# Will this change to a Trainium2 kernel pass its check?

The kernel runs 3 model parts in a row (gptneo, yuan, nllbd) on the 8 cores of one Trainium2 chip. It is written with Tile and Bass and kept as a source tree under src/, which a build step joins into one file. The check builds it, runs it in the instruction-level simulator with the race detector on, and compares the outputs with a reference. The source before the change passes.

## The change

~~~diff
--- a/src/nllbd/finish.py
+++ b/src/nllbd/finish.py
@@ -12,5 +12,6 @@
 def out(k):
     for c, x in enumerate(banks(k)):
         y = k.sb("y2")[:, 4 * c:4 * c + 4, :].rearrange("p r f -> p (r f)")
-        k.dve.mark(k.nc.vector.tensor_tensor(out=k.sb("n_out")[:, c * 512:c * 512 + 512], in0=x, in1=y, op=OP.add))
+        p = k.dve.mark(k.nc.vector.tensor_tensor(out=k.sb(f"n_out{c}")[:], in0=x, in1=y, op=OP.add))
+        k.ends(p, f"n_out{c}")
 
--- a/src/nllbd/loads.py
+++ b/src/nllbd/loads.py
@@ -10,14 +10,15 @@
 def _whole(k, name, v, n):
     w = k.ins["nllbd_" + v].rearrange("(k p) n -> p k n", p=128)
     return [k.stream.load(name, w[:, t, :], lambda x: x[:, t, :]) for t in range(n)]
-def first(k, after):
+def memory(k, after):
     k.sp.wait(*after)
     _whole(k, "n_mem", "mem", MEM_TILES)
-    _tiled(k, ("ck", "cv", "q", "k", "v"))
-    _line(k, "n_bo", "o")
+    _tiled(k, ("ck", "cv"))
 def self_weights(k, after):
-    k.sp.wait(*after)
+    qkv = _tiled(k, ("q", "k", "v"), after)
+    line = _line(k, "n_bo", "o")
     _whole(k, "n_wo", "w_o", TILES)
+    return qkv, line
 def cross_weights(k, after):
     q, = _tiled(k, ("cq",), after)
     line = _line(k, "n_bco", "co")
--- a/src/nllbd/plan.py
+++ b/src/nllbd/plan.py
@@ -7,6 +7,6 @@
                ("n_kp", [128, 2, 128], BF), ("n_vp", [128, 2, 128], BF))
     arena.plan("flow", 0, ("n_xn", [128, 1024], BF), ("n_h", [128, 8, 128], BF), ("n_q", [128, 128], BF), ("n_e", [128, 2, 384], F32), ("n_p", [128, 2, 384], BF),
                ("n_pt", [128, 6, 128], BF), ("n_mt", [128, 128], BF), ("n_hid", [128, 4, 128], BF), ("n_part", [128, 8, 128], BF), ("n_ys", [128, 128], BF),
-               ("n_out", [128, 1024], BF), ("n_y1", [128, 2048], BF), ("n_stat", [128, 32], F32))
+               ("n_out0", [128, 512], BF), ("n_out1", [128, 512], BF), ("n_y1", [128, 2048], BF), ("n_stat", [128, 32], F32))
     arena.plan("mail", 16 * KB, ("mixa", [128, 8, 128], BF), ("mixc", [128, 8, 128], BF), ("parts1", [128, 8, 128], BF), ("y2", [128, 8, 128], BF))
 
--- a/src/nllbd/self_in.py
+++ b/src/nllbd/self_in.py
@@ -4,12 +4,13 @@
 def query(k, source, name, ready):
     k.dve.wait(ready)
     return k.dve.mark(k.nc.vector.tensor_scalar(out=k.sb("n_q")[:], in0=source, scalar1=bias(k, name), scalar2=SCALE, op0=OP.add, op1=OP.mult))
-def run(k, tiles):
+def run(k, tiles, landed):
     nc, pe, act, h = k.nc, k.pe, k.act, k.sb("n_h")
     banks = [k.bank(b)[:, 0:128] for b in QKV_BANKS]
     done = []
     for i, n in enumerate("qkv"):
         w = k.sb("n_w" + n)
+        pe.wait(landed[i])
         for t in range(TILES):
             pe.wait(tiles[t])
             a, b = (h, w) if n == "v" else (w, h)
--- a/src/schedule.py
+++ b/src/schedule.py
@@ -59,6 +59,7 @@
             if c % 4 == 3:
                 kept += scores.keep(k, c // 4, scored, cleared)
         landed = [y_loads.cache(k, "v", c, (turned[c][1],)) for c in range(CHUNKS)]
+        n_loads.memory(k, (projected, scored))
         normed, diag = soften.rows(k, kept, new)
         weights = soften.columns(k, normed, cleared)
         values.begin(k, v, diag)
@@ -75,31 +76,31 @@
         out.run(k, 0)
     x.gather(k.arena.peek("y1")[0:64], k.arena.peek("y_ys0")[:])
     with k.stage("yuan_out"):
-        come = out.run(k, 1)
-        n_loads.first(k, (come,))
+        memory_turned = memory.turned(k)
+        out.run(k, 1)
         residual.begin(k)
-        warm.run(k, WARM_BANK, 20)
+        memory.projected(k, memory_turned)
     x.gather(k.arena.peek("y1")[64:128], k.arena.peek("y_ys1")[:])
     with k.stage("nllbd_self"):
         ready = residual.add_first(k)
-        n_loads.self_weights(k, ready[:1])
-        finish.yuan(k)
+        qkv, line = n_loads.self_weights(k, ready[:1])
         tiles = rows.normed(k, residual.banks(k), "a", ready)
         self_mix.mask(k)
-        self_mix.run(k, *self_in.run(k, tiles))
-        residual.add_bias(k, "n_bo")
+        self_mix.run(k, *self_in.run(k, tiles, qkv))
+        residual.add_bias(k, "n_bo", line)
+        warm.run(k, WARM_BANK, 24)
     x.gather(k.arena.peek("mixa")[:], k.arena.peek("n_mt")[:])
-    with k.stage("nllbd_memory"):
-        memory.projected(k, memory.turned(k))
     with k.stage("nllbd_cross"):
         come, ready = residual.add_projected(k, "mixa", "n_wo")
         q, line = n_loads.cross_weights(k, (come,))
         tiles = rows.normed(k, residual.banks(k), "c", ready)
         cross.run(k, tiles, q)
         residual.add_bias(k, "n_bco", line)
-        warm.run(k, CQ_BANK, 16)
+        warm.run(k, CQ_BANK, 24)
     nc.sync.dma_start(out=outs[0][:, :], in_=k.arena.peek("y0")[:])
     x.gather(k.arena.peek("mixc")[:], k.arena.peek("n_mt")[:])
+    with k.stage("yuan_rows"):
+        finish.yuan(k)
     with k.stage("nllbd_mlp"):
         come, ready = residual.add_projected(k, "mixc", "n_wco")
         w_up, w_down = n_loads.mlp_weights(k, (come,))
@@ -113,5 +114,6 @@
     x.gather(k.arena.peek("y2")[:], k.arena.peek("n_ys")[:])
     with k.stage("nllbd_out"):
         finish.out(k)
-    nc.sync.dma_start(out=outs[2][:, :], in_=k.arena.peek("n_out")[:])
+    for c, engine in enumerate((nc.sync, nc.scalar)):
+        engine.dma_start(out=outs[2][:, c * 512:c * 512 + 512], in_=k.arena.peek(f"n_out{c}")[:])
 
~~~

## Review

The diff moves n_loads.memory, memory.turned, memory.projected and finish.yuan to other stages in src/schedule.py. Which stages, gathers and tiles surround these hunks before the change, and what stands ahead of the moved calls?

~~~text
$ cat -n src/schedule.py | sed -n '38,117p'
38	    with k.stage("gptneo_sum"):
39	        reduce.run(k)
40	    x.gather_rows(k.arena.peek("y0")[:], k.arena.peek("g_ys")[:])
41	    with k.stage("yuan"):
42	        landed = [y_loads.cache(k, "k", c, ()) for c in range(CHUNKS)]
43	        y_loads.out_weights(k)
44	        free, turned = {}, []
45	        for c in range(AHEAD):
46	            turned.append(keys.turn_chunk(k, c, landed[c], free))
47	        tiles, root = y_norm.run(k)
48	        qk, v, projected = project.run(k, tiles, root)
49	        qt, new = rope.run(k, qk)
50	        k.pool.wait(projected)
51	        k.pool.mark(nc.gpsimd.memset(k.sb("y_spad")[:], 0.0))
52	        cleared = k.pool.mark(nc.gpsimd.memset(k.sb("y_blk")[:], 0.0))
53	        memory.clear(k)
54	        kept = []
55	        for c in range(CHUNKS):
56	            if c + AHEAD < CHUNKS:
57	                turned.append(keys.turn_chunk(k, c + AHEAD, landed[c + AHEAD], free))
58	            scored = scores.chunk(k, c, turned[c][0], qt)
59	            if c % 4 == 3:
60	                kept += scores.keep(k, c // 4, scored, cleared)
61	        landed = [y_loads.cache(k, "v", c, (turned[c][1],)) for c in range(CHUNKS)]
62	        normed, diag = soften.rows(k, kept, new)
63	        weights = soften.columns(k, normed, cleared)
64	        values.begin(k, v, diag)
65	        for c in range(4):
66	            mixed = values.chunk(k, c, landed[c], weights)
67	        values.finish(k, 0, mixed)
68	    x.gather(k.arena.peek("mix0")[:], k.arena.peek("y_mt0")[:])
69	    with k.stage("yuan_late"):
70	        for c in range(4, CHUNKS):
71	            mixed = values.chunk(k, c, landed[c], weights)
72	        values.finish(k, 1, mixed)
73	    x.gather(k.arena.peek("mix1")[:], k.arena.peek("y_mt1")[:])
74	    with k.stage("yuan_out_early"):
75	        out.run(k, 0)
76	    x.gather(k.arena.peek("y1")[0:64], k.arena.peek("y_ys0")[:])
77	    with k.stage("yuan_out"):
78	        come = out.run(k, 1)
79	        n_loads.first(k, (come,))
80	        residual.begin(k)
81	        warm.run(k, WARM_BANK, 20)
82	    x.gather(k.arena.peek("y1")[64:128], k.arena.peek("y_ys1")[:])
83	    with k.stage("nllbd_self"):
84	        ready = residual.add_first(k)
85	        n_loads.self_weights(k, ready[:1])
86	        finish.yuan(k)
87	        tiles = rows.normed(k, residual.banks(k), "a", ready)
88	        self_mix.mask(k)
89	        self_mix.run(k, *self_in.run(k, tiles))
90	        residual.add_bias(k, "n_bo")
91	    x.gather(k.arena.peek("mixa")[:], k.arena.peek("n_mt")[:])
92	    with k.stage("nllbd_memory"):
93	        memory.projected(k, memory.turned(k))
94	    with k.stage("nllbd_cross"):
95	        come, ready = residual.add_projected(k, "mixa", "n_wo")
96	        q, line = n_loads.cross_weights(k, (come,))
97	        tiles = rows.normed(k, residual.banks(k), "c", ready)
98	        cross.run(k, tiles, q)
99	        residual.add_bias(k, "n_bco", line)
100	        warm.run(k, CQ_BANK, 16)
101	    nc.sync.dma_start(out=outs[0][:, :], in_=k.arena.peek("y0")[:])
102	    x.gather(k.arena.peek("mixc")[:], k.arena.peek("n_mt")[:])
103	    with k.stage("nllbd_mlp"):
104	        come, ready = residual.add_projected(k, "mixc", "n_wco")
105	        w_up, w_down = n_loads.mlp_weights(k, (come,))
106	        tiles = rows.normed(k, residual.banks(k), "m", ready)
107	        mlp.down(k, mlp.up(k, tiles, w_up), w_down)
108	        warm.run(k, UP_BANKS[0], 16)
109	    nc.sync.dma_start(out=outs[1][:, :], in_=k.arena.peek("n_y1")[:])
110	    x.swap(k.arena.peek("parts1")[:], k.arena.peek("n_part")[:])
111	    with k.stage("nllbd_sum"):
112	        finish.add_up(k)
113	    x.gather(k.arena.peek("y2")[:], k.arena.peek("n_ys")[:])
114	    with k.stage("nllbd_out"):
115	        finish.out(k)
116	    nc.sync.dma_start(out=outs[2][:, :], in_=k.arena.peek("n_out")[:])
~~~

Lines 41-81 show that the memory loads leave the stage yuan_out, where they waited on out.run, for the stage yuan after line 61, after the scores. The lines did not show offsets. The hazards so far are bytes that the early loads may share with live yuan tiles, and banks for memory.turned in yuan_out. Where is every arena plan placed, for the diff's n_ tiles and the yuan tiles?

~~~text
$ grep -rnE 'arena\.(plan|region|place|alias|area)|\("y_|\("n_|KB' src
src/gptneo/plan.py:3:    arena.plan("flow", 0, ("g_up", [128, 16, 1024], BF), ("g_down", [128, 8, 2048], BF))
src/gptneo/plan.py:4:    arena.plan("work", 0, ("g_x", [128, 2048], BF), ("g_xn", [128, 2048], BF), ("g_h", [128, 16, 128], BF))
src/gptneo/plan.py:5:    arena.plan("work", 12 * 1024, ("g_stat", [128, 28], F32))
src/gptneo/plan.py:6:    arena.plan("work", 4 * 1024, ("g_part", [128, 2048], BF), ("g_hid", [128, 8, 128], BF))
src/gptneo/plan.py:7:    arena.plan("work", 12 * 1024, ("g_ys", [16, 2048], BF))
src/gptneo/plan.py:8:    arena.plan("mail", 0, ("parts0", [128, 2048], BF), ("y0", [128, 2048], BF))
src/nllbd/self_in.py:6:    return k.dve.mark(k.nc.vector.tensor_scalar(out=k.sb("n_q")[:], in0=source, scalar1=bias(k, name), scalar2=SCALE, op0=OP.add, op1=OP.mult))
src/nllbd/self_in.py:8:    nc, pe, act, h = k.nc, k.pe, k.act, k.sb("n_h")
src/nllbd/self_in.py:12:        w = k.sb("n_w" + n)
src/nllbd/self_in.py:23:        kp = act.mark(nc.scalar.activation(out=k.sb("n_kp")[own, i, :], in_=banks[1][own], func=FN.Identity, bias=b[own], scale=1.0))
src/nllbd/self_in.py:27:        vp = k.dve.mark(nc.vector.tensor_copy(out=k.sb("n_vp")[:, i, own], in_=banks[2][:, own]))
src/nllbd/mixing.py:5:    nc, pt, at, points = k.nc, k.sb("n_pt"), 0, []
src/nllbd/mixing.py:21:    k.ends(k.dve.mark(nc.vector.tensor_scalar(out=k.sb("n_mt")[:], in0=out, scalar1=bias(k, name), scalar2=None, op0=OP.add)), "n_mt")
src/nllbd/self_mix.py:7:    s, e, p = k.bank(SELF_BANK)[:, 0:256], k.sb("n_e"), k.sb("n_p")
src/nllbd/self_mix.py:9:    m = k.nc.tensor.matmul(out=s, lhsT=k.sb("n_q")[:], rhs=k.sb("n_kp")[:].rearrange("p h r -> p (h r)"), start=False, stop=True)
src/nllbd/self_mix.py:13:    ready = soft.rows(k, [s[:, i * 128:i * 128 + 128] for i in range(2)], [e[:, i, 0:128] for i in range(2)], pr, k.sb("n_stat")[:, 24:28], [point],
src/nllbd/self_mix.py:15:    values = [k.sb("n_vp")[:, i, :] for i in range(2)]
src/nllbd/cross.py:6:    nc, pe, h = k.nc, k.pe, k.sb("n_h")
src/nllbd/cross.py:11:        m = nc.tensor.matmul(out=out, lhsT=k.sb("n_wcq")[:, t, :], rhs=h[:, t, :], start=t == 0, stop=t == TILES - 1)
src/nllbd/cross.py:15:    ready = [pe.mark(nc.tensor.matmul(out=s[i], lhsT=k.sb("n_q")[:], rhs=k.sb("n_ck")[:, i, :], start=True, stop=True)) for i in range(2)]
src/nllbd/cross.py:17:    e, p, cv = k.sb("n_e"), k.sb("n_p"), k.sb("n_cv")
src/nllbd/cross.py:18:    ready = soft.rows(k, s, [e[:, i, :] for i in range(2)], [p[:, i, :] for i in range(2)], k.sb("n_stat")[:, 24:28], ready)
src/nllbd/mlp.py:6:    nc, pe, h, hid, w, b = k.nc, k.pe, k.sb("n_h"), k.sb("n_hid"), k.sb("n_up"), bias(k, "nllbd_b_up")
src/nllbd/mlp.py:26:    nc, hid, w, part = k.nc, k.sb("n_hid"), k.sb("n_down"), k.sb("n_part")
src/nllbd/rows.py:6:    xn, h, stat = k.sb("n_xn"), k.sb("n_h"), k.sb("n_stat")
src/nllbd/plan.py:2:KB = 1024
src/nllbd/plan.py:4:    arena.plan("keys", 0, *((f"n_w{n}", [128, 8, 128], BF) for n in ("q", "k", "v", "cq", "ck", "cv")), ("n_wo", [128, 8, 1024], BF),
src/nllbd/plan.py:5:               ("n_wco", [128, 8, 1024], BF), ("n_up", [128, 8, 512], BF), ("n_down", [128, 4, 1024], BF), ("n_bo", [1, 1024], BF), ("n_bco", [1, 1024], BF))
src/nllbd/plan.py:6:    arena.plan("near", 0, ("n_mem", [128, 3, 1024], BF), ("n_memt", [128, 8, 384], BF), ("n_ck", [128, 2, 384], BF), ("n_cv", [128, 3, 2, 128], BF),
src/nllbd/plan.py:7:               ("n_kp", [128, 2, 128], BF), ("n_vp", [128, 2, 128], BF))
src/nllbd/plan.py:8:    arena.plan("flow", 0, ("n_xn", [128, 1024], BF), ("n_h", [128, 8, 128], BF), ("n_q", [128, 128], BF), ("n_e", [128, 2, 384], F32), ("n_p", [128, 2, 384], BF),
src/nllbd/plan.py:9:               ("n_pt", [128, 6, 128], BF), ("n_mt", [128, 128], BF), ("n_hid", [128, 4, 128], BF), ("n_part", [128, 8, 128], BF), ("n_ys", [128, 128], BF),
src/nllbd/plan.py:10:               ("n_out", [128, 1024], BF), ("n_y1", [128, 2048], BF), ("n_stat", [128, 32], F32))
src/nllbd/plan.py:11:    arena.plan("mail", 16 * KB, ("mixa", [128, 8, 128], BF), ("mixc", [128, 8, 128], BF), ("parts1", [128, 8, 128], BF), ("y2", [128, 8, 128], BF))
src/nllbd/memory.py:6:    mem, memt, points = k.sb("n_mem"), k.sb("n_memt"), []
src/nllbd/memory.py:13:    for n in ("n_ck", "n_cv", "n_kp", "n_vp"):
src/nllbd/memory.py:17:    nc, memt = k.nc, k.sb("n_memt")
src/nllbd/memory.py:21:        m = nc.tensor.matmul(out=out, lhsT=k.sb("n_wck")[:, t, :], rhs=memt[:, t, :], start=t == 0, stop=t == TILES - 1)
src/nllbd/memory.py:23:    ck, b = k.sb("n_ck"), bias(k, "nllbd_b_ck")
src/nllbd/memory.py:31:            m = nc.tensor.matmul(out=out[:, a, :], lhsT=memt[:, t, a * 128:a * 128 + 128], rhs=k.sb("n_wcv")[:, t, :],
(101 lines in all)
~~~

src/nllbd/plan.py:4-7 put n_wq to n_wcv at the head of the region keys and n_mem at the head of near. The yuan side was cut off from the list. The regions keys, near and flow lead to the yuan plan beside the gptneo plan. Which yuan tiles lie in keys and near, and at which offsets?

~~~text
$ cat -n src/yuan/plan.py | sed -n '1,40p'
1	from src.common.kinds import BF, F32
2	from src.yuan.config import CHUNKS, PAIRS
3	KB = 1024
4	def place(arena):
5	    arena.plan("flow", 0, *((f"y_kv{c}", [128, PAIRS, 512], BF) for c in range(CHUNKS)))
6	    arena.plan("keys", 0, ("y_kt", [128, 64, 4, 128], BF))
7	    arena.plan("near", 0, *((f"y_w{n}", [128, 16, 256], BF) for n in "qkvo"))
8	    arena.plan("work", 0, ("y_h", [128, 16, 128], BF), ("y_qk", [128, 4, 2, 64], F32), ("y_t1", [128, 4, 2, 64], F32), ("y_t2", [128, 4, 2, 64], F32),
9	               ("y_rot", [128, 4, 2, 64], BF), ("y_qt", [128, 64, 2, 2], BF), ("y_dg", [128, 2, 128], BF), ("y_pe", [128, 4, 2, 32], F32),
10	               ("y_pn", [128, 4, 2, 2, 32], BF), ("y_mt0", [128, 128], BF), ("y_mt1", [128, 128], BF), ("y_vnew", [128, 2, 128], BF))
11	    arena.plan("work", 0, ("y_spad", [128, 4, 128], F32), ("y_blk", [128, 4, 4, 64], BF), ("y_ys0", [64, 256], BF), ("y_ys1", [64, 256], BF))
12	    arena.plan("work", 6 * KB, ("y_sq1", [128, 1024], BF), ("y_sq2", [128, 1024], BF))
13	    arena.plan("fixed", 7 * KB - 64, ("y_stat", [128, 16], F32))
14	    arena.plan("mail", 8 * KB, ("mix0", [128, 8, 128], BF), ("mix1", [128, 8, 128], BF), ("y1", [128, 8, 256], BF))
~~~

src/yuan/plan.py:6-7 put y_kt at keys 0 (65536 bytes) and y_wq, y_wk at near 0 and 8192; n_wck starts at 8192 and n_mem takes 0 to 6144, so both early loads land on yuan tiles and rest on projected and scored. From the diff's memory.turned and memory.projected: which banks, waits and writers do they use?

~~~text
$ cat -n src/nllbd/memory.py | sed -n '1,45p'
1	from src.common import evac, turn
2	from src.common.vectors import bias
3	from src.common.kinds import FN, OP
4	from src.nllbd.config import CK_BANK, CV_BANK, MEM_BANKS, MEM_TILES, TILES
5	def turned(k):
6	    mem, memt, points = k.sb("n_mem"), k.sb("n_memt"), []
7	    for a in range(MEM_TILES):
8	        p = turn.blocks(k, MEM_BANKS[a], [mem[:, a, t::TILES] for t in range(TILES)])
9	        lane = k.act if a == 1 else k.dve
10	        points.append(evac.copy(k, lane, memt[:, :, a * 128:a * 128 + 128], k.half(MEM_BANKS[a]).rearrange("p (t r) -> p t r", t=TILES), p))
11	    return points
12	def clear(k):
13	    for n in ("n_ck", "n_cv", "n_kp", "n_vp"):
14	        p = k.pool.mark(k.nc.gpsimd.memset(k.sb(n)[:], 0.0))
15	    return p
16	def projected(k, ready):
17	    nc, memt = k.nc, k.sb("n_memt")
18	    k.pe.wait(*ready)
19	    out = k.bank(CK_BANK)[:, 0:384]
20	    for t in range(TILES):
21	        m = nc.tensor.matmul(out=out, lhsT=k.sb("n_wck")[:, t, :], rhs=memt[:, t, :], start=t == 0, stop=t == TILES - 1)
22	    p = k.pe.mark(m)
23	    ck, b = k.sb("n_ck"), bias(k, "nllbd_b_ck")
24	    k.dve.wait(p)
25	    k.dve.mark(nc.vector.tensor_scalar(out=ck[0:64, 0, :], in0=out[0:64], scalar1=b[0:64], scalar2=None, op0=OP.add))
26	    k.act.wait(p)
27	    k.act.mark(nc.scalar.activation(out=ck[64:128, 1, :], in_=out[64:128], func=FN.Identity, bias=b[64:128], scale=1.0))
28	    out = k.bank(CV_BANK)[:, 0:384].rearrange("p (a f) -> p a f", a=MEM_TILES)
29	    for a in range(MEM_TILES):
30	        for t in range(TILES):
31	            m = nc.tensor.matmul(out=out[:, a, :], lhsT=memt[:, t, a * 128:a * 128 + 128], rhs=k.sb("n_wcv")[:, t, :],
32	                                 start=a == t == 0, stop=t == TILES - 1, skip_group_check=True)
33	    k.dve.wait(k.pe.mark(m))
34	    for i in range(2):
35	        own = slice(i * 64, i * 64 + 64)
36	        k.dve.mark(nc.vector.tensor_copy(out=k.sb("n_cv")[:, :, i, own], in_=out[:, :, own]))
~~~

src/nllbd/memory.py:5-21 hold no wait on the landing of n_mem, n_wck or n_wcv; line 18 waits on the turned points. The stage edges from yuan through yuan_late and yuan_out_early to yuan_out are then what may guard the reads. From k.stage, k.stream and k.ends of the diff: where are the stage, the stream and the lane classes defined?

~~~text
$ grep -rnE 'def (stage|load|ends|mark|wait|peek|sb|plan|bank|half|gather|gather_rows|drain|blocks|copy|begin|run|open|close)\b|^class |_BANKS? ?=|_BANKS?, ' src
src/gptneo/down.py:2:from src.gptneo.config import DOWN_BANKS, HIDDEN
src/gptneo/down.py:3:def run(k, hid_ready, landed):
src/gptneo/norm.py:5:def run(k, landed, spread, ident):
src/gptneo/reduce.py:3:def run(k):
src/gptneo/config.py:5:TURN_BANKS = (2, 3)
src/gptneo/config.py:6:UP_BANKS = (0, 1)
src/gptneo/config.py:7:DOWN_BANKS = (4, 5, 6, 7)
src/gptneo/config.py:8:SUM_BANKS = (0, 1, 2, 3)
src/gptneo/up.py:3:from src.gptneo.config import HIDDEN, TILES, UP_BANKS, UP_CHUNK
src/gptneo/up.py:4:def run(k, h_ready, landed):
src/nllbd/self_in.py:3:from src.nllbd.config import QKV_BANKS, SCALE, TILES
src/nllbd/self_in.py:7:def run(k, tiles):
src/nllbd/mixing.py:4:def run(k, groups, ready, values_ready, turn_banks, mix_bank, name):
src/nllbd/self_mix.py:3:from src.nllbd.config import QKV_BANKS, SELF_BANK, SELF_MIX, SELF_TURN
src/nllbd/self_mix.py:6:def run(k, q, kp, vp):
src/nllbd/cross.py:3:from src.nllbd.config import CQ_BANK, CROSS_BANKS, CROSS_MIX, CROSS_TURN, MEM_TILES, TILES
src/nllbd/cross.py:5:def run(k, tiles, landed):
src/nllbd/cross.py:16:    warm.run(k, CQ_BANK, 10)
src/nllbd/config.py:5:ROW_BANKS = (0, 1)
src/nllbd/config.py:6:TURN_BANKS = (2, 3)
src/nllbd/config.py:7:MEM_BANKS = (4, 5, 6)
src/nllbd/config.py:8:CK_BANK, CV_BANK = 7, 4
src/nllbd/config.py:9:QKV_BANKS = (4, 5, 6)
src/nllbd/config.py:10:SELF_BANK, SELF_TURN, SELF_MIX = 7, 2, 3
src/nllbd/config.py:11:CQ_BANK, CROSS_BANKS, CROSS_TURN, CROSS_MIX = 6, (4, 5), (2, 3), 7
src/nllbd/config.py:12:WARM_BANK = 7
src/nllbd/config.py:13:UP_BANKS, DOWN_BANKS, SUM_BANK = (4, 5), (6, 7), 4
src/nllbd/mlp.py:4:from src.nllbd.config import DOWN_BANKS, HIDDEN, TILES, UP_BANKS
src/nllbd/rows.py:4:from src.nllbd.config import TILES, TURN_BANKS, WARM_BANK
src/nllbd/rows.py:9:    warm.run(k, WARM_BANK, 16)
src/nllbd/rows.py:13:    warm.run(k, WARM_BANK, 5)
src/nllbd/memory.py:4:from src.nllbd.config import CK_BANK, CV_BANK, MEM_BANKS, MEM_TILES, TILES
src/nllbd/residual.py:1:from src.nllbd.config import ROW_BANKS, TILES
src/nllbd/residual.py:4:def begin(k):
src/schedule.py:6:from src.nllbd.config import CQ_BANK, UP_BANKS, WARM_BANK
src/schedule.py:13:def run(tc, ins, outs, stack):
src/schedule.py:81:        warm.run(k, WARM_BANK, 20)
src/schedule.py:100:        warm.run(k, CQ_BANK, 16)
src/common/turn.py:2:def blocks(k, bank, sources):
src/common/warm.py:1:def run(k, bank, n):
(79 lines in all)
~~~

src/nllbd/config.py:5-12 set MEM_BANKS to 4, 5, 6, CK_BANK and WARM_BANK to 7, and CV_BANK to 4. The list was cut inside src/common, after warm.py:1, and shows nothing of src/yuan; the stage, stream and lanes likely lie in the part not shown. What do their definitions show?

~~~text
$ grep -rnE 'def |^class |tile_critical|release|wait_ge|then_inc|sem_clear|_BANKS? ?=|^[A-Z_, ]+ = |add_instruction|critical|\.tile\(|alloc' src/common
src/common/sums.py:1:def add_parts(k, out, box, n, others):
src/common/soft.py:2:def rows(k, scores, e, out, stat, ready, shared=None):
src/common/turn.py:2:def blocks(k, bank, sources):
src/common/turn.py:7:def scaled_dve(k, bank, out, gain, bias, ready):
src/common/turn.py:13:def scaled_act(k, bank, out, gain, bias, ready):
src/common/norm.py:2:def moments(k, pieces, stat, ready):
src/common/norm.py:10:def inverse_root(k, out, value, eps, ready, scale=1.0):
src/common/norm.py:16:def centred(k, out, x, stat, ready):
src/common/norm.py:19:def centred_halves(k, outs, pieces, stat, ready, eps):
src/common/warm.py:1:def run(k, bank, n):
src/common/arena.py:3:KB = 1024
src/common/arena.py:4:REGIONS = {
src/common/arena.py:12:WIDTH = {BF: 2, F32: 4}
src/common/arena.py:13:class Arena:
src/common/arena.py:14:    def __init__(self, nc, stack):
src/common/arena.py:21:    def plan(self, region, at, *rows):
src/common/arena.py:28:            self.tensors[name] = self.nc.alloc_sbuf_tensor_at(name, shape, dtype, offset=self.start[region] + at)
src/common/arena.py:30:    def peek(self, name):
src/common/arena.py:32:    def __getitem__(self, name):
src/common/banks.py:2:class Banks:
src/common/banks.py:3:    def __init__(self, nc):
src/common/banks.py:4:        self.banks = [nc.alloc_psum_tensor(f"bank{i}", [128, 512], F32) for i in range(8)]
src/common/banks.py:6:    def floats(self, i):
src/common/banks.py:9:    def halves(self, i):
src/common/stream.py:2:RING = 12
src/common/stream.py:3:class Stream:
src/common/stream.py:4:    def __init__(self, k):
src/common/stream.py:6:        self.sems = [k.tc.alloc_semaphore(f"load{i}") for i in range(RING)]
src/common/stream.py:10:    def restart(self):
src/common/stream.py:12:    def load(self, name, source, part=None, after=(), run=None):
src/common/stream.py:20:        k.nc.sync.dma_start(out=part(tensor) if part else tensor[:], in_=source, max_dma_last_dim=run).then_inc(sem, 16)
src/common/stream.py:25:    def group(self, label, engine, loads):
src/common/stream.py:27:        sem = self.groups[label] = k.tc.alloc_semaphore(label)
src/common/stream.py:30:            engine.dma_start(out=part(t), in_=source).then_inc(sem, 16)
src/common/kinds.py:2:BF = mybir.dt.bfloat16
src/common/kinds.py:4:OP = mybir.AluOpType
src/common/kinds.py:5:FN = mybir.ActivationFunctionType
src/common/kinds.py:6:AX = mybir.AxisListType
src/common/kinds.py:7:CORES = list(range(8))
src/common/kinds.py:8:EVERY = [CORES]
(82 lines in all)
~~~

The list shows src/common/stream.py with a ring of 12 semaphores, a restart at line 10 and DMA increments of 16 at line 20; the stage itself was not among the lines shown, and the yuan banks were not in it. How does a load choose and reuse a ring semaphore, and what does restart do, now that nllbd_memory loads join the ring in the stage yuan?

~~~text
$ cat -n src/common/stream.py | sed -n '1,50p'
1	from src.common.lane import Point
2	RING = 12
3	class Stream:
4	    def __init__(self, k):
5	        self.k = k
6	        self.sems = [k.tc.alloc_semaphore(f"load{i}") for i in range(RING)]
7	        self.groups = {}
8	        self.turn = 0
9	        self.restart()
10	    def restart(self):
11	        self.counts = [0] * RING
12	    def load(self, name, source, part=None, after=(), run=None):
13	        k, slot = self.k, self.turn % RING
14	        self.turn += 1
15	        sem = self.sems[slot]
16	        if self.counts[slot]:
17	            k.sp.wait(Point(sem, self.counts[slot], k.section))
18	        k.sp.wait(*after)
19	        tensor = k.arena.peek(name)
20	        k.nc.sync.dma_start(out=part(tensor) if part else tensor[:], in_=source, max_dma_last_dim=run).then_inc(sem, 16)
21	        self.counts[slot] += 16
22	        point = Point(sem, self.counts[slot], k.section)
23	        k.lists(point, tensor)
24	        return point
25	    def group(self, label, engine, loads):
26	        k, tensors = self.k, {}
27	        sem = self.groups[label] = k.tc.alloc_semaphore(label)
28	        for name, part, source in loads:
29	            t = tensors.setdefault(name, k.arena.peek(name))
30	            engine.dma_start(out=part(t), in_=source).then_inc(sem, 16)
31	        point = Point(sem, 16 * len(loads), k.section)
32	        k.lists(point, *tensors.values())
33	        return point
~~~

src/common/stream.py:13-24 answer: each load takes the next of 12 slots, SP waits for the slot's former count, and the point carries k.section with k.lists recording the tensor; restart zeroes the counts at line 11. What do section, lists, ends and stage do with those points at a stage edge, and which file holds them?

~~~text
$ grep -rnE 'section|def lists|def ends|def stage|restart|\.ends\(|k\.lists|BANK.*=|out_weights|stream\.|listed|tile_critical' src
src/gptneo/down.py:15:    k.ends(done[-1], "g_down")
src/gptneo/down.py:19:    k.ends(points[2], "g_part")
src/gptneo/down.py:20:    k.ends(points[3], "g_part")
src/gptneo/config.py:5:TURN_BANKS = (2, 3)
src/gptneo/config.py:6:UP_BANKS = (0, 1)
src/gptneo/config.py:7:DOWN_BANKS = (4, 5, 6, 7)
src/gptneo/config.py:8:SUM_BANKS = (0, 1, 2, 3)
src/gptneo/up.py:16:    k.ends(done[-1], "g_up")
src/gptneo/loads.py:6:    return [k.stream.load("g_x", x[:, c * 1024:c * 1024 + 1024], lambda t: t[:, c * 1024:c * 1024 + 1024]) for c in range(2)]
src/gptneo/loads.py:10:    ups = [k.stream.load("g_up", up[:, c:c + UP_CHUNK, :], lambda t: t[:, c:c + UP_CHUNK, :]) for c in range(0, TILES, UP_CHUNK)]
src/gptneo/loads.py:11:    downs = [k.stream.load("g_down", down[:, m, :], lambda t: t[:, m, :]) for m in range(HIDDEN)]
src/nllbd/mixing.py:21:    k.ends(k.dve.mark(nc.vector.tensor_scalar(out=k.sb("n_mt")[:], in0=out, scalar1=bias(k, name), scalar2=None, op0=OP.add)), "n_mt")
src/nllbd/self_mix.py:5:    k.nc.tensor.matmul(out=k.bank(SELF_BANK)[:, 0:256], lhsT=k.sb("ident")[:], rhs=k.sb("mask")[:], start=True, stop=False)
src/nllbd/config.py:5:ROW_BANKS = (0, 1)
src/nllbd/config.py:6:TURN_BANKS = (2, 3)
src/nllbd/config.py:7:MEM_BANKS = (4, 5, 6)
src/nllbd/config.py:8:CK_BANK, CV_BANK = 7, 4
src/nllbd/config.py:9:QKV_BANKS = (4, 5, 6)
src/nllbd/config.py:10:SELF_BANK, SELF_TURN, SELF_MIX = 7, 2, 3
src/nllbd/config.py:11:CQ_BANK, CROSS_BANKS, CROSS_TURN, CROSS_MIX = 6, (4, 5), (2, 3), 7
src/nllbd/config.py:12:WARM_BANK = 7
src/nllbd/config.py:13:UP_BANKS, DOWN_BANKS, SUM_BANK = (4, 5), (6, 7), 4
src/nllbd/mlp.py:32:        k.ends(evac.copy(k, k.dve if c == 0 else k.act, out, k.bank(bank), k.pe.mark(i)), "n_part")
src/nllbd/memory.py:10:        points.append(evac.copy(k, lane, memt[:, :, a * 128:a * 128 + 128], k.half(MEM_BANKS[a]).rearrange("p (t r) -> p t r", t=TILES), p))
src/nllbd/memory.py:28:    out = k.bank(CV_BANK)[:, 0:384].rearrange("p (a f) -> p a f", a=MEM_TILES)
src/nllbd/loads.py:7:    return [k.stream.load("n_w" + n, k.ins["nllbd_w_" + n].rearrange("(p k) n -> p k n", k=TILES), after=after) for n in names]
src/nllbd/loads.py:9:    return k.stream.load(name, k.ins["nllbd_b_" + v].rearrange("(a n) -> a n", a=1))
src/nllbd/loads.py:12:    return [k.stream.load(name, w[:, t, :], lambda x: x[:, t, :]) for t in range(n)]
src/nllbd/loads.py:27:    up = k.stream.load("n_up", k.ins["nllbd_w_up"].rearrange("(p k) n -> p k n", k=TILES), after=after)
src/schedule.py:43:        y_loads.out_weights(k)
src/common/stream.py:9:        self.restart()
src/common/stream.py:10:    def restart(self):
src/common/stream.py:17:            k.sp.wait(Point(sem, self.counts[slot], k.section))
src/common/stream.py:22:        point = Point(sem, self.counts[slot], k.section)
src/common/stream.py:23:        k.lists(point, tensor)
src/common/stream.py:31:        point = Point(sem, 16 * len(loads), k.section)
src/common/stream.py:32:        k.lists(point, *tensors.values())
src/common/lane.py:5:    section: int
src/common/lane.py:9:        self.section, self.count, self.seen = 0, 0, {}
src/common/lane.py:10:    def restart(self, section):
(77 lines in all)
~~~

The list was cut after src/common/lane.py:10, which restarts a lane per section, and those lines did not show what the stage edge does. From k.stage, k.lists and k.section: are they defined in src/yuan, and which banks does src/yuan set for the stages beside the moved memory work?

~~~text
$ grep -rnE 'def (stage|lists|ends|sb)\(|contextmanager|yield|self\.section|tile_critical|^[A-Z_, ]*BANKS?,? |k\.bank\(|k\.half\(|^class K' src/yuan
src/yuan/config.py:6:KEY_BANKS = (0, 1, 2, 3)
src/yuan/config.py:7:TURN_BANKS = (6, 7)
src/yuan/config.py:8:QK_BANK, V_BANK, Q_BANK = 4, 5, 6
src/yuan/config.py:9:SCORE_BANKS = (4, 5)
src/yuan/config.py:10:FOLD_BANK, BACK_BANK = 6, 7
src/yuan/config.py:11:MIX_BANKS = (0, 1)
src/yuan/config.py:12:OUT_BANKS = (2, 3)
src/yuan/values.py:5:    return k.bank(MIX_BANKS[half])[:, 0:128].rearrange("e (n b h) -> e n b h", b=2, h=2)
src/yuan/project.py:6:    out = [k.bank(QK_BANK)[:, 0:256], k.bank(QK_BANK)[:, 256:512], k.bank(V_BANK)[:, 0:256]]
src/yuan/project.py:14:    qk = act.mark(nc.scalar.activation(out=k.sb("y_qk")[:].rearrange("p a b c -> p (a b c)"), in_=k.bank(QK_BANK), func=FN.Copy, scale=r))
src/yuan/rope.py:16:    pq = k.half(Q_BANK)[:, 0:256].rearrange("e (h n b) -> e h n b", h=2, b=2)
src/yuan/soften.py:6:    s = k.bank(FOLD_BANK)[:, 0:256].rearrange("p (a h s) -> p a h s", a=4, h=2)
src/yuan/soften.py:36:    source = k.half(BACK_BANK)[:, 0:512].rearrange("p (a n b) -> p b a n", a=4, b=2)
src/yuan/scores.py:5:    return k.bank(SCORE_BANKS[half]).rearrange("p (n a q) -> p n a q", a=4, q=4)
src/yuan/out.py:4:    nc, mix, wo, out = k.nc, k.sb(f"mix{half}"), k.sb("y_wo"), k.bank(OUT_BANKS[half])[0:64, 0:256]
src/yuan/keys.py:13:        free[bank] = evac.copy(k, lane, kt[:, n:n + 2].rearrange("p n a s -> p (n a s)"), k.half(bank), read)
~~~

src/yuan/config.py:11-12 put the mixes in banks 0, 1 and the outputs in 2, 3, so memory banks 4 to 7 are apart from out.run. The stage was not defined in src/yuan. In which file are stage, lists and ends, and in which lines does project return the point that guards near?

~~~text
$ grep -rnE 'def (stage|lists|ends|reads|waits)\(|self\.section|tile_critical|yield|^    def |return .*mark\(|pe\.mark\(m\)$|^from src.common.(kit|kernel|stage|core|desk)' src
src/nllbd/self_in.py:6:    return k.dve.mark(k.nc.vector.tensor_scalar(out=k.sb("n_q")[:], in0=source, scalar1=bias(k, name), scalar2=SCALE, op0=OP.add, op1=OP.mult))
src/nllbd/self_mix.py:10:    point = k.pe.mark(m)
src/nllbd/memory.py:22:    p = k.pe.mark(m)
src/nllbd/residual.py:22:                come = k.pe.mark(m)
src/schedule.py:3:from src.common.kernel import Kernel
src/common/sums.py:6:    return k.pe.mark(m)
src/common/turn.py:6:    return k.pe.mark(t)
src/common/turn.py:11:    return [dve.mark(nc.vector.tensor_scalar(out=out[:, i, :], in0=turned[:, i * 128:i * 128 + 128], scalar1=gain[:, i:i + 1],
src/common/turn.py:17:    return [act.mark(nc.scalar.activation(out=out[:, i, :], in_=turned[:, i * 128:i * 128 + 128], scale=gain[:, i:i + 1], **how(i)))
src/common/norm.py:9:    return dve.mark(nc.vector.bn_aggr(out=stat[:, 0:2], in_=raw))
src/common/norm.py:15:    return act.mark(nc.scalar.activation(out=out, in_=out, func=FN.Exp, scale=-0.5))
src/common/norm.py:18:    return k.dve.mark(k.nc.vector.tensor_scalar(out=out, in0=x, scalar1=stat[:, 0:1], scalar2=stat[:, 2:3], op0=OP.subtract, op1=OP.mult))
src/common/norm.py:27:    return first, act.mark(nc.scalar.activation(out=outs[1], in_=pieces[1], func=FN.Identity, bias=stat[:, 3:4], scale=stat[:, 2:3]))
src/common/warm.py:4:    k.pe.mark(m)
src/common/arena.py:14:    def __init__(self, nc, stack):
src/common/arena.py:21:    def plan(self, region, at, *rows):
src/common/arena.py:30:    def peek(self, name):
src/common/arena.py:32:    def __getitem__(self, name):
src/common/banks.py:3:    def __init__(self, nc):
src/common/banks.py:6:    def floats(self, i):
src/common/banks.py:9:    def halves(self, i):
src/common/stream.py:4:    def __init__(self, k):
src/common/stream.py:10:    def restart(self):
src/common/stream.py:12:    def load(self, name, source, part=None, after=(), run=None):
src/common/stream.py:25:    def group(self, label, engine, loads):
src/common/evac.py:3:    return lane.mark(k.nc.vector.tensor_copy(out=out, in_=source) if lane is k.dve else k.nc.scalar.copy(out=out, in_=source))
src/common/lane.py:7:    def __init__(self, tc, name, engine):
src/common/lane.py:9:        self.section, self.count, self.seen = 0, 0, {}
src/common/lane.py:10:    def restart(self, section):
src/common/lane.py:11:        self.section, self.count, self.seen = section, 0, {}
src/common/lane.py:12:    def mark(self, instruction):
src/common/lane.py:15:        return Point(self.sem, self.count, self.section)
src/common/lane.py:16:    def wait(self, *points):
src/common/lane.py:18:            if p is not None and p.section == self.section and self.seen.get(p.sem.num, 0) < p.value:
src/common/vectors.py:37:    return dve.mark(nc.vector.tensor_copy(out=k.sb("biases")[:, 0:EARLY_BIASES], in_=turned))
src/common/vectors.py:48:    return dve.mark(nc.vector.tensor_copy(out=k.sb("biases")[:, EARLY_BIASES:18], in_=turned))
src/common/exchange.py:3:    def __init__(self, k, stack, boxes, sends):
src/common/exchange.py:7:    def _send(self, out, mine, **pattern):
src/common/exchange.py:11:    def gather_rows(self, out, mine):
src/common/exchange.py:13:    def swap_rows(self, out, mine):
(63 lines in all)
~~~

src/schedule.py:3 imports Kernel from src/common/kernel.py; src/common/lane.py:18 skips a wait whose point has another section. The return of project was not shown. Reading on in kernel.py: what does a stage edge wait for, which points do lists and ends add, and when does the section advance?

~~~text
$ cat -n src/common/kernel.py | sed -n '1,80p'
1	from contextlib import contextmanager
2	from src.common.arena import Arena
3	from src.common.banks import Banks
4	from src.common.lane import Lane
5	from src.common.stream import Stream
6	class Kernel:
7	    def __init__(self, tc, ins, outs, stack):
8	        nc = tc.nc
9	        self.tc, self.nc, self.ins, self.outs = tc, nc, ins, outs
10	        self.arena, self.banks = Arena(nc, stack), Banks(nc)
11	        self.sb, self.bank, self.half = self.arena.__getitem__, self.banks.floats, self.banks.halves
12	        self.pe, self.act = Lane(tc, "pe", nc.tensor), Lane(tc, "act", nc.scalar)
13	        self.dve, self.pool = Lane(tc, "dve", nc.vector), Lane(tc, "pool", nc.gpsimd)
14	        self.sp = Lane(tc, "sp", nc.sync)
15	        self.lanes = [self.pe, self.act, self.dve, self.pool, self.sp]
16	        self.section, self.done = 0, None
17	        self.stream = Stream(self)
18	        self.tables = {"exp": "natural_log_exp_and_others", "gelu": "gelu_apprx_tanh_and_others"}
19	    def lists(self, point, *tensors):
20	        self.done.setdefault((point.sem, point.value), []).extend(t[:] for t in tensors)
21	    def ends(self, point, *names):
22	        self.named.update(names)
23	        self.lists(point, *(self.arena.peek(n) for n in names))
24	    def set_apart(self):
25	        if (self.dve.sem, self.dve.count) in self.done:
26	            self.dve.mark(self.nc.vector.memset(self.sb("pad")[:, 0:1], 0.0))
27	        if (self.act.sem, self.act.count) in self.done:
28	            self.act.mark(self.nc.scalar.copy(out=self.sb("pad")[:, 1:2], in_=self.sb("eps")[:, 0:1]))
29	    def table(self, which):
30	        self.nc.scalar.preload_act_table_set(self.tables[which])
31	    @contextmanager
32	    def stage(self, name):
33	        self.section += 1
34	        self.done, self.named = {}, set()
35	        for lane in self.lanes:
36	            lane.restart(self.section)
37	        self.stream.restart()
38	        self.arena.used.clear()
39	        self.banks.used.clear()
40	        with self.tc.tile_critical(name=name, done=self.done):
41	            yield
42	            self.set_apart()
43	            last = [(lane.sem, lane.count) for lane in self.lanes if lane.count]
44	            used = [self.arena.peek(n) for n in sorted(self.arena.used - self.named)] + [self.banks.banks[i] for i in sorted(self.banks.used)]
45	            for key in last:
46	                self.done.setdefault(key, []).extend(t[:] for t in used)
~~~

src/common/kernel.py:19-46 answer: loads are listed under their own semaphore and value, other used tensors and banks under each lane's last mark, and tile_critical gets both at the edge. From y_kt, projected, scored and finish.yuan: who reads y_kt, n_y1, y0 and y1, and where do the points and the late biases come from?

~~~text
$ grep -rnE 'y_kt|"y_w|n_y1|sb\("y[01]"\)|vectors\.|def (yuan|chunk|add_bias|add_first)\(|return .*pe\.mark|return qk|return .*scored|done = |projected =|m = nc\.tensor\.matmul\(out=s|return last|line' src
src/gptneo/down.py:11:        done = [nc.tensor.matmul(out=y[q], lhsT=hid[:, m, :], rhs=down[:, m, q * 512:q * 512 + 512], start=False, stop=m == HIDDEN - 1)
src/gptneo/down.py:14:            done = [pe.mark(i) for i in done]
src/gptneo/up.py:8:    done = []
src/nllbd/self_in.py:10:    done = []
src/nllbd/plan.py:10:               ("n_out", [128, 1024], BF), ("n_y1", [128, 2048], BF), ("n_stat", [128, 32], F32))
src/nllbd/finish.py:5:def yuan(k):
src/nllbd/finish.py:6:    more = k.sb("y1")[:].rearrange("p r f -> p (r f)")
src/nllbd/finish.py:7:    k.pool.mark(k.nc.gpsimd.tensor_tensor(out=k.sb("n_y1")[:], in0=k.sb("y0")[:], in1=more, op=OP.add))
src/nllbd/loads.py:8:def _line(k, name, v):
src/nllbd/loads.py:17:    _line(k, "n_bo", "o")
src/nllbd/loads.py:23:    line = _line(k, "n_bco", "co")
src/nllbd/loads.py:25:    return q, line
src/nllbd/residual.py:6:        k.nc.tensor.matmul(out=out, lhsT=k.sb("ident")[:], rhs=k.sb("y0")[:, c * 512:c * 512 + 512], start=True, stop=False, skip_group_check=True)
src/nllbd/residual.py:7:def add_first(k):
src/nllbd/residual.py:10:        more = k.sb("y1")[:, 2 * c:2 * c + 2, :].rearrange("p r f -> p (r f)")
src/nllbd/residual.py:13:def add_bias(k, line, landed=None):
src/nllbd/residual.py:16:        k.nc.tensor.matmul(out=out, lhsT=k.sb("ones")[:], rhs=k.sb(line)[:, c * 512:c * 512 + 512], start=False, stop=False, skip_group_check=True)
src/schedule.py:17:    vectors.place(k.arena)
src/schedule.py:26:        small = vectors.load_early(k)
src/schedule.py:28:        late = vectors.load_late(k)
src/schedule.py:30:        spread = vectors.spread_early(k, small, ident, TURN_BANKS[1])
src/schedule.py:35:        vectors.spread_late(k, late, TURN_BANKS[0])
src/schedule.py:48:        qk, v, projected = project.run(k, tiles, root)
src/schedule.py:96:        q, line = n_loads.cross_weights(k, (come,))
src/schedule.py:99:        residual.add_bias(k, "n_bco", line)
src/schedule.py:109:    nc.sync.dma_start(out=outs[1][:, :], in_=k.arena.peek("n_y1")[:])
src/common/sums.py:6:    return k.pe.mark(m)
src/common/turn.py:6:    return k.pe.mark(t)
src/common/kernel.py:16:        self.section, self.done = 0, None
src/build.py:53:                sys.exit(f"{path_of(name)}:{n.lineno}: import src modules at the top of the file, by full path")
src/build.py:59:                            sys.exit(f"{path_of(name)}:{n.lineno}: write 'import {a.name} as x'")
src/build.py:64:                        self.names[a.asname or a.name] = (n.module, a.name, n.lineno)
src/build.py:75:        module, there, line = self.names[name]
src/build.py:76:        return load(module).resolve(there, f"{path_of(self.name)}:{line}")
src/build.py:78:    def edit(self, line, col, old, new):
src/build.py:80:            self.edits.append((line, col, old, new))
src/build.py:85:        at = f"{path_of(self.name)}:{getattr(n, 'lineno', 0)}"
src/build.py:87:            assert isinstance(n.ctx, ast.Load) and n.lineno == n.end_lineno, f"{at}: not supported"
src/build.py:89:            self.edits.append((n.lineno, n.col_offset, n.end_col_offset, new))
src/build.py:95:                self.edit(n.lineno, n.col_offset, n.id, new)
(67 lines in all)
~~~

The last lines show finish.yuan on Pool reading y0 and y1 into n_y1, and the late biases spread at src/schedule.py:35. They did not show the y_kt readers, nor where projected and scored are marked. Those origins, SELF_BANK's readers before the added warm matmuls, and Tile's treatment of the done lists stay open. Does the changed kernel pass with these points weighed as likely safe?

## Verdict

1. The change moves the memory loads into stage yuan, memory work into yuan_out, q, k, v loads into nllbd_self, finish.yuan behind mixc, and splits n_out.
2. Memory: n_mem (near 0 to 6144) covers y_wq; n_wck and n_wcv (keys 8192 to 12288) cover y_kt (yuan/plan.py:6-7, nllbd/plan.py:4-6). Formerly the wait on come and the stage edges guarded this; now SP waits for projected and scored. This weighs most. Their marks and the y_kt readers were not read; likely PE marks behind the last reads, so open but likely safe.
3. Landing: memory.py:5-21 has no DMA wait. stream.py:22-23 lists each load, and kernel.py:40 gives the list to tile_critical, as before. Tile's own handling was not read.
4. Ring: stream.py:16-17 waits for a slot's former count before reuse within a stage.
5. Banks: memory takes 4 to 7; out.run takes 2, 3 and residual 0, 1 (yuan/config.py:12, nllbd/config.py:5-8). CV reuses bank 4 after memory.py:18.
6. self_in waits on landed; add_bias gets line. Biases are spread at schedule.py:35.
7. finish.py:6-7 reads y0 and y1 on Pool; mixc lies beyond y1 in mail, and schedule.py:109 sends n_y1 later.
8. Warm matmuls on bank 7 follow self_mix; its readers are likely ordered, but unread. Each n_out half is listed by its own mark.
9. No hazard read fires; passes is the likely result.

Forecast: passes.

## The check

~~~text
tile_stack_gptneo_yuan_nllbd.py: 47 modules, 1081 lines
Relative error of output 0 in the simulator: 2.825e-03
Relative error of output 1 in the simulator: 4.175e-03
Relative error of output 2 in the simulator: 6.456e-03
1 passed
~~~

## What the pass rests on

The check passed, and says nothing of the reason. The wait in n_loads.memory is the candidate, yet src/schedule.py:61 makes the v loads ahead of it on SP wait for turned points. From turn_chunk: which engine marks the second of its two values, and does that point already lie behind the projection?

~~~text
$ cat -n src/yuan/keys.py | sed -n '1,30p'
1	from src.common import evac, turn
2	from src.yuan.config import KEY_BANKS, PAIRS
3	EMPTIES = "DADAD"
4	def turn_chunk(k, c, landed, free):
5	    kv, kt = k.sb(f"y_kv{c}"), k.sb("y_kt")
6	    k.pe.wait(landed)
7	    points = []
8	    for j, bank in enumerate(KEY_BANKS):
9	        k.pe.wait(free.get(bank))
10	        read = turn.blocks(k, bank, [kv[:, 2 * j + i, a * 128:a * 128 + 128] for i in range(2) for a in range(4)])
11	        lane = k.dve if EMPTIES[(c * len(KEY_BANKS) + j) % 5] == "D" else k.act
12	        n = c * PAIRS + 2 * j
13	        free[bank] = evac.copy(k, lane, kt[:, n:n + 2].rearrange("p n a s -> p (n a s)"), k.half(bank), read)
14	        points.append(free[bank])
15	    k.ends(read, f"y_kv{c}")
16	    return points, read
~~~

From self_in in the diff: how do the new pe.wait(landed[i]) and the matmul loop stand in src/nllbd/self_in.py, and does another wait in that loop cover the loads of n_wq, n_wk and n_wv?

~~~text
$ cat -n src/nllbd/self_in.py | sed -n '1,32p'
1	from src.common.vectors import bias
2	from src.common.kinds import FN, OP
3	from src.nllbd.config import QKV_BANKS, SCALE, TILES
4	def query(k, source, name, ready):
5	    k.dve.wait(ready)
6	    return k.dve.mark(k.nc.vector.tensor_scalar(out=k.sb("n_q")[:], in0=source, scalar1=bias(k, name), scalar2=SCALE, op0=OP.add, op1=OP.mult))
7	def run(k, tiles, landed):
8	    nc, pe, act, h = k.nc, k.pe, k.act, k.sb("n_h")
9	    banks = [k.bank(b)[:, 0:128] for b in QKV_BANKS]
10	    done = []
11	    for i, n in enumerate("qkv"):
12	        w = k.sb("n_w" + n)
13	        pe.wait(landed[i])
14	        for t in range(TILES):
15	            pe.wait(tiles[t])
16	            a, b = (h, w) if n == "v" else (w, h)
17	            m = nc.tensor.matmul(out=banks[i], lhsT=a[:, t, :], rhs=b[:, t, :], start=t == 0, stop=t == TILES - 1)
18	        done.append(pe.mark(m))
19	    q = query(k, banks[0], "nllbd_b_q", done[0])
20	    act.wait(done[1])
21	    b = bias(k, "nllbd_b_k")
22	    for i in range(2):
23	        own = slice(i * 64, i * 64 + 64)
24	        kp = act.mark(nc.scalar.activation(out=k.sb("n_kp")[own, i, :], in_=banks[1][own], func=FN.Identity, bias=b[own], scale=1.0))
25	    k.dve.wait(done[2])
26	    for i in range(2):
27	        own = slice(i * 64, i * 64 + 64)
28	        vp = k.dve.mark(nc.vector.tensor_copy(out=k.sb("n_vp")[:, i, own], in_=banks[2][:, own]))
29	    return q, kp, vp
~~~

src/yuan/keys.py:10-16 answers that the second value is the point of turn.blocks, marked on PE at src/common/turn.py:6; the last chunk's point lies behind project.run in schedule.py. In self_in.py the remaining loop wait, line 15, is on tiles. What does the check report without line 13?

The wait at src/nllbd/self_in.py:13 orders the PE matmuls behind the DMA loads of n_wq, n_wk and n_wv, which the change moved into the same stage, nllbd_self. No stage edge now stands between those loads and their reads, and line 15 waits on tiles, the normed rows. The three loads, one line and eight n_wo pieces fill the 12 ring slots once, so no slot is reused in the stage. Without line 13 the reads of the weights are unordered with the DMA writes, and the race detector should report a race.

~~~diff
--- a/src/nllbd/self_in.py
+++ b/src/nllbd/self_in.py
@@ -10,7 +10,6 @@
     done = []
     for i, n in enumerate("qkv"):
         w = k.sb("n_w" + n)
-        pe.wait(landed[i])
         for t in range(TILES):
             pe.wait(tiles[t])
             a, b = (h, w) if n == "v" else (w, h)
~~~

Data race: the race detector likely raises RaceCondition between the DMA write of n_wq, n_wk or n_wv and a PE matmul read in nllbd_self. A bad read is the less likely alternative, if the bytes land late.

~~~text
tile_stack_gptneo_yuan_nllbd.py: 47 modules, 1080 lines
E   concourse.bass_interp.WorkerRaceCondition: Worker process crashed during simulation: 1 (exit code 1), 2 (exit code 1), 3 (exit code 1), 4 (exit code 1), 5 (exit code 1), 6 (exit code 1), 7 (exit code 1), 8 (exit code 1)
E   Worker 1 raised bass_rust.RaceCondition: Single-core race (core 0)
E   READ(timed_kernel/n_wq_161) without proper synchronization with prior op WRITE(timed_kernel/n_wq_161) that updates load6 to 64, but this READ only waited on load6 >= 48. The prior op is SDMA packets on HWDGE queue of SP (qSPDynamicHW) engines 0,1,2,3,4,5,6,7,8,9,10,11,12,13,14,15 (#42 on engine 0).
E   Prior Instruction I-1939 :  SP DMACopy wait:S[pe]>=36 out=[dt.bfloat16@timed_kernel/n_wq_161_set:[[1024, 128], [1, 1024]]] in=[dt.bfloat16@nllbd_w_q_set:[[1024, 128], [1, 1024]]] queue=qSPDynamicHW mode=Copy oob_is_err=True cce_op=AluOpType.bypass single_packet=False ant_dge_precooked=True  update:S[load6]+=16 layer=timed_kernel
E   Current Instruction I-2013 :  PE Matmult wait:S[dve]>=104 out=[dt.float32@bank4_set:[[512, 128], [1, 128]]] in=[dt.bfloat16@timed_kernel/n_h_180_set:[[1024, 128], [1, 128]], dt.bfloat16@timed_kernel/n_wq_161_set:[[1024, 128], [1, 128]]] start_tensor_calc=True stop_tensor_calc=False tile_size=(128, 128) tile_position=(0, 0)  layer=timed_kernel
E   Prior WRITE AP: PhysicalAccessPattern(ap=[[1024, 128], [1, 1024]], offset=0, dtype=dt.bfloat16, dynamic_ap_info=None, memref='timed_kernel/n_wq_161', memsetref='timed_kernel/n_wq_161_set', shape_register=None, bass_ap=None)
E   Current READ AP: PhysicalAccessPattern(ap=[[1024, 128], [1, 128]], offset=0, dtype=dt.bfloat16, dynamic_ap_info=None, memref='timed_kernel/n_wq_161', memsetref='timed_kernel/n_wq_161_set', shape_register=None, bass_ap=None)
E   Shadow view of prior WRITE:421
E   Shadow view of current READ:598
E   Prior Instruction Traceback:
E     File "test_sim_stack_gptneo_yuan_nllbd.py", line 1161, in test_tile_stack_gptneo_yuan_nllbd
E       _rtest()
E     File "test_sim_stack_gptneo_yuan_nllbd.py", line 867, in test_tile_stack_gptneo_yuan_nllbd
E       _ret = tile_stack_gptneo_yuan_nllbd_kernel(tc, ins, outs)
E     File "src/main.py:9, in tile_stack_gptneo_yuan_nllbd_kernel
E       schedule__run(tc, ins, outs, stack)
E     File "src/schedule.py:86, in schedule__run
E       qkv, line = nllbd_loads__self_weights(k, ready[:1])
E     File "src/nllbd/loads.py:18, in nllbd_loads__self_weights
E       qkv = nllbd_loads___tiled(k, ("q", "k", "v"), after)
E     File "src/nllbd/loads.py:7, in nllbd_loads___tiled
E       return [k.stream.load("n_w" + n, k.ins["nllbd_w_" + n].rearrange("(p k) n -> p k n", k=nllbd_config__TILES), after=after) for n in names]
E     File "src/common/stream.py:20, in load
E       k.nc.sync.dma_start(out=part(tensor) if part else tensor[:], in_=source, max_dma_last_dim=run).then_inc(sem, 16)
E   Current Instruction Traceback:
E     File "test_sim_stack_gptneo_yuan_nllbd.py", line 1161, in test_tile_stack_gptneo_yuan_nllbd
E       _rtest()
E     File "test_sim_stack_gptneo_yuan_nllbd.py", line 867, in test_tile_stack_gptneo_yuan_nllbd
E       _ret = tile_stack_gptneo_yuan_nllbd_kernel(tc, ins, outs)
E     File "src/main.py:9, in tile_stack_gptneo_yuan_nllbd_kernel
E       schedule__run(tc, ins, outs, stack)
E     File "src/schedule.py:89, in schedule__run
E       nllbd_self_mix__run(k, *nllbd_self_in__run(k, tiles, qkv))
E     File "src/nllbd/self_in.py:16, in nllbd_self_in__run
E       m = nc.tensor.matmul(out=banks[i], lhsT=a[:, t, :], rhs=b[:, t, :], start=t == 0, stop=t == nllbd_config__TILES - 1)
E   caused by RuntimeError: in instruction I-2013: OpDebugInfo(OpDebugInfoData { op_name: None, tensorizer_id: None, filename: Some("tile_stack_gptneo_yuan_nllbd.py"), lineno: Some(468), bass_funcname: Some("nllbd_self_in__run"), kernel_name: Some("test_tile_stack_gptneo_yuan_nllbd:timed_kernel"), 
E   (The other workers' errors are in this exception's `raised`, and on stderr.)
1 failed
~~~

## Why

In the changed kernel, src/nllbd/loads.py loads n_wq, n_wk and n_wv on SP's queue inside stage nllbd_self, where PE also reads them. src/nllbd/self_in.py:13 makes PE wait for each load's point before its matmuls. With that line removed, the race detector raised RaceCondition: PE's read of n_wq had waited only for load6 >= 48, while the DMA write brings load6 to 64. The runs do not isolate the rest: the early n_mem, n_wck and n_wcv loads over yuan tiles, the later finish.yuan and the split n_out passed together, and the wait on projected and scored was not tested alone. In this kernel, q, k and v weights loaded in an earlier stage passed without a landing wait in self_in; loaded in the reading stage, they passed with it, and without it the read of n_wq raced.

Read before the verdict: src/schedule.py:38-117, src/yuan/plan.py:1-40, src/nllbd/memory.py:1-45, src/common/stream.py:1-50, src/common/kernel.py:1-80.
